# Will this change to a Trainium2 kernel pass its check?

The kernel runs 3 model parts in a row (swinl, vae, smol135) on the 8 cores of one Trainium2 chip. It is written with Tile and Bass and kept as a source tree under src/, which a build step joins into one file. The check builds it, runs it in the instruction-level simulator with the race detector on, and compares the outputs with a reference. The source before the change passes.

## The change

~~~diff
--- a/src/common/arena.py
+++ b/src/common/arena.py
@@ -4,7 +4,7 @@
 CONST = [
     ("c_tab32", F, 428), ("c_tab16", B, 256), ("c_ones", B, 128), ("c_ones32", F, 128), ("c_eps", F, 3),
     ("c_rows0", B, 128), ("c_vec0", F, 6), ("c_rows1", B, 128), ("c_vec1", F, 88), ("c_edge", F, 2),
-    ("v_xs", B, 118, 4), ("v_st1", F, 8, 8), ("v_st2", F, 8, 8), ("v_st3", F, 8, 8), ("d_rt", F, 2, 2, 2),
+    ("v_xs", B, 118, 4), ("v_st1", F, 8, 8), ("v_st2", F, 8, 8), ("v_st3", F, 8, 8), ("d_rt", F, 2, 2, 2), ("d_x1all", F, 8, 10),
 ]
 ATT = [
     ("s_x", B, 3, 768), ("s_h", B, 3, 768), ("s_ht", B, 6, 320), ("s_wq", B, 6, 384), ("s_wk", B, 6, 384), ("s_wv", B, 6, 384),
@@ -37,9 +37,9 @@
 UP = [(f"s_wup{c}", B, 6, 768) for c in range(4)]
 UP_NEXT = [
     ("v_hn", B, 8, 512), ("v_p", B, 768), ("v_mx", F, 4), ("v_rec", F, 112), ("v_pt", B, 8, 112), ("v_ph", B, 4, 112), ("v_mix", B, 4, 112), ("v_yt", B, 4, 96), ("v_yo", B, 512),
-    ("d_wd", B, 2, 576), ("d_raw", B, 256), ("d_swap", B, 256), ("d_rs", F, 1), ("d_h2", B, 5, 32), ("d_sq2", B, 5, 32), ("d_vnew", B, 3, 2, 64), ("d_sc", F, 12, 36), ("d_e", B, 12, 36), ("d_qa", F, 3, 18), ("d_qr", B, 2, 9, 2), ("d_kr", B, 3, 2),
+    ("d_wd", B, 2, 576), ("d_raw", B, 192), ("d_swap", B, 192), ("d_rs", F, 1), ("d_h2", B, 5, 32), ("d_sq2", B, 5, 32), ("d_vnew", B, 3, 2, 64), ("d_sc", F, 12, 36), ("d_e", B, 12, 36), ("d_qa", F, 3, 18), ("d_qr", B, 2, 9, 2), ("d_kr", B, 3, 2),
     ("d_nx", F, 18), ("d_mx", B, 18), ("d_m18", F, 1), ("d_dg", B, 18), ("d_mb", F, 18), ("d_es", F, 18), ("d_rec", F, 18), ("d_un", F, 18, 2), ("d_mix", B, 2, 9),
-    ("d_x", B, 5, 2), ("d_sq", B, 80), ("d_r", F, 32), ("d_h", B, 80), ("d_x1", F, 5, 2), ("d_x1all", F, 8, 10),
+    ("d_x", B, 5, 2), ("d_sq", B, 80), ("d_r", F, 32), ("d_h", B, 80), ("d_x1", F, 5, 2),
     ("d_hid", B, 32), ("d_gs", F, 32), ("d_us", F, 32), ("d_parts", F, 8, 80), ("d_tot", F, 80), ("d_y2", B, 80), ("d_yo", B, 640),
 ]
 DOWN = [(f"s_wdn{c}", B, 6, 768) for c in range(4)]
--- a/src/smol135/attn.py
+++ b/src/smol135/attn.py
@@ -10,11 +10,12 @@
     h, squares = project.tokens(m, y1, there, m.xin, m.fills)
     yt = attend.save(m, y1, there)
     last = keys.flip(m, range(7, keys.UNITS), (4, 6), ("dve", "dve"), h)
-    raw, swap, vnew = project.project(m, (1, 0), h, squares)
-    save_y1 = vae_rows.run(m, 2, yt)
+    raw, swap, values = project.project(m, (1, 0, 2), h, squares)
+    save_y1 = vae_rows.run(m, 3, yt)
     mlp.later_down(m, hidden, 12, 18)
     e = rope.run(m, (7, 0), raw, swap)
     S.preload_act_table_set("exp_and_others")
+    vnew = project.values(m, 2, values)
     rows = [save_y1()]
     e = scores.scores(m, 1, 4, e, *last)
     st.wait("act", mlp.later_down(m, hidden, 18, HIDDEN))
@@ -23,7 +24,7 @@
     halves = scores.softmax(m, 1, (6, 0), e)
     rows.insert(0, save_y0())
     sent = exchange.to_first(m, rows)
-    e = mix.mix(m, 3, 7, halves, vnew, *m.loads["vn"])
+    e = mix.mix(m, 2, 7, halves, vnew, *m.loads["vn"])
     x1 = mix.out(m, 6, e, *m.loads["wo"])
     st.wait("pool", x1)
     for send in exchange.sends(m):
--- a/src/smol135/config.py
+++ b/src/smol135/config.py
@@ -1,5 +1,5 @@
 PAIRS, BLOCKS, HEADS, FEATS = 6, 11, 9, 5
 EPS = 1e-6
 COLS = 6
-GROUPS = ((0, 256), (256, 512), (512, 768), (768, 960))
+WIDE = 192
 
--- a/src/smol135/keys.py
+++ b/src/smol135/keys.py
@@ -8,7 +8,7 @@
     st.wait("pe", *there)
     for unit, bank, engine in zip(units, banks, on):
         a, b = 8 * unit, min(8 * unit + 8, PAIRS * BLOCKS)
-        st.wait("pe", *m.loads["kn"][a // BLOCKS : (b - 1) // BLOCKS + 1])
+        st.wait("pe", *m.loads["kn"][a // (3 * BLOCKS) : (b - 1) // (3 * BLOCKS) + 1])
         ps, e = pipes.flips(m, bank, [flat[:, t, :] for t in range(a, b)])
         keys = flat[:, a:b, :].rearrange("p t k -> p (t k)")
         st.wait(engine, e)
--- a/src/smol135/plan.py
+++ b/src/smol135/plan.py
@@ -1,17 +1,12 @@
-def cache(m, n, pairs):
+def cache(m, n):
     t, src = (m.d.kn if n == "k" else m.d.vn), m.ins[f"smol135_{n}_past"]
-    return [(t[:, j].rearrange("p t d -> p (t d)"), src[j // 3, j % 3, :, :].rearrange("(p t) d -> p (t d)", p=128)) for j in pairs]
+    return [(t[:, 3 * b : 3 * b + 3].rearrange("p h t d -> p h (t d)"), src[b, :, :, :].rearrange("h (p t) d -> p h (t d)", p=128)) for b in range(2)]
 def tall(m, view, n):
     src = m.ins["smol135_" + n]
     return [(view[:, 0:4, :], src[0:512, :].rearrange("(k p) o -> p k o", p=128)), (view[0:64, 4, :], src[512:576, :])]
 def projections(m):
-    w, out = m.d.w3, []
-    groups = w[:, :, 0:768].rearrange("p k (g c) -> p k g c", g=3)
-    for name, cols, n in (("w_q", slice(0, 192), 192), ("w_k", slice(192, 256), 64)):
-        src = m.ins["smol135_" + name]
-        out += [(groups[:, 0:4, g, cols], src[0:512, n * g : n * g + n].rearrange("(k p) c -> p k c", p=128)) for g in range(3)]
-        out += [(groups[0:64, 4, :, cols], src[512:576, :].rearrange("p (g c) -> p g c", g=3))]
-    return out + tall(m, w[:, :, 768:960], "w_v")
+    w = m.d.w3
+    return tall(m, w[:, :, 0:576], "w_q") + tall(m, w[:, :, 576:768], "w_k") + tall(m, w[:, :, 768:960], "w_v")
 def out(m):
     return [(m.d.wo[0:64, :, :], m.ins["smol135_w_o"][:, :].rearrange("(h d) o -> d h o", d=64))]
 def mlp(m):
--- a/src/smol135/prep.py
+++ b/src/smol135/prep.py
@@ -1,7 +1,7 @@
 def run(m):
     d, st, G = m.d, m.st, m.nc.gpsimd
     st.wait("pool", m.up3, m.conv2)
-    fills = [(d.sc[:, 11, :], -1e30)] + [(t[:], 0.0) for t in (d.vnew, d.kr, d.qr, d.h2, d.sq2, d.raw, d.swap, d.x, d.x1, d.parts)]
+    fills = [(d.sc[:, 11, :], -1e30)] + [(t[:], 0.0) for t in (d.vnew, d.kr, d.qr, d.h2, d.sq2, d.x, d.x1, d.parts)]
     fills += [(t[64:128, 4, :], 0.0) for t in (d.wg, d.wu)]
     for view, value in fills:
         if view.shape[0] < 128:
--- a/src/smol135/project.py
+++ b/src/smol135/project.py
@@ -1,6 +1,6 @@
 from src.common.api import ALU, COPY, SQRT, ds
 from src.common.consts import column
-from src.smol135.config import FEATS, GROUPS
+from src.smol135.config import FEATS, WIDE
 from src.vae.config import N
 def tokens(m, y1, *there):
     d, st, V = m.d, m.st, m.nc.vector
@@ -16,8 +16,8 @@
     rows = lambda bank, g, n: m.bank[bank][32 * g : 32 * g + 32, 0:n]
     st.wait("pe", h, *m.loads["w3"])
     for k in range(FEATS):
-        for g, (a, b) in enumerate(GROUPS):
-            i = P.matmul(rows(banks[0], g, b - a), lhsT=d.h2[:, k, :], rhs=d.w3[:, k, a:b], start=k == 0, stop=k == FEATS - 1)
+        for g in range(4):
+            i = P.matmul(rows(banks[0], g, WIDE), lhsT=d.h2[:, k, :], rhs=d.w3[:, k, WIDE * g : WIDE * g + WIDE], start=k == 0, stop=k == FEATS - 1)
     done = st.pe(i)
     st.wait("pe", squares)
     for k in range(FEATS):
@@ -26,12 +26,18 @@
     st.wait("act", st.pe(i))
     st.wait("dve", st.act(S.activation(out=d.rs[:], in_=m.bank[banks[1]][:, 0:1], func=SQRT, scale=1.0 / 576, bias=m.c.eps[:, 1:2])))
     st.wait("act", done, st.dve(V.reciprocal(d.rs[:], d.rs[:])))
-    raw = st.act(S.activation(out=d.raw[:, 0:192], in_=m.bank[banks[0]][:, 0:192], func=COPY, scale=d.rs[:]))
-    raw = st.act(S.activation(out=d.raw[0:96, 192:256], in_=m.bank[banks[0]][0:96, 192:256], func=COPY, scale=d.rs[0:96]))
+    for k in range(FEATS):
+        i = P.matmul(rows(banks[2], 0, WIDE), lhsT=d.h2[:, k, :], rhs=d.w3[:, k, 4 * WIDE : 5 * WIDE], start=k == 0, stop=k == FEATS - 1)
+    values = st.pe(i)
+    raw = st.act(S.activation(out=d.raw[:], in_=m.bank[banks[0]][:, 0:WIDE], func=COPY, scale=d.rs[:]))
     st.wait("dve", raw)
-    halves = lambda t: t[0:96, :].rearrange("p (h c i) -> p h c i", c=2, i=32)
+    halves = lambda t: t[:].rearrange("p (h c i) -> p h c i", c=2, i=32)
     for c in range(2):
         i = V.tensor_copy(halves(d.swap)[:, :, c, :], halves(d.raw)[:, :, 1 - c, :])
     swap = st.dve(i)
-    return raw, swap, st.dve(V.tensor_copy(d.vnew[:2, :, 0, :], d.raw[96:98, 0:192].rearrange("p (h i) -> p h i", i=64)))
+    return raw, swap, values
+def values(m, bank, there):
+    st, d = m.st, m.d
+    st.wait("act", there)
+    return st.act(m.nc.scalar.activation(out=d.vnew[:2, :, 0, :], in_=m.bank[bank][0:2, 0:WIDE].rearrange("p (h i) -> p h i", i=64), func=COPY, scale=d.rs[0:2]))
 
--- a/src/smol135/rope.py
+++ b/src/smol135/rope.py
@@ -1,11 +1,12 @@
 from src.common.api import ALU, COPY
 def turn(m, bank, src):
-    by_group = m.c.eye.rearrange("p (g c) -> p g c", c=32)[:, 0:3, 0:2]
-    by_token = by_group.rearrange("p g b -> p b g")
+    by_token = m.c.eye.rearrange("p (g c) -> p c g", c=32)[:, 0:2, 0:3]
     out = m.bank[bank][:, 0:20].rearrange("p (b h) -> p b h", b=2)
     for n, (rows, cols) in enumerate((((64, 128), (0, 64)), ((0, 128), (0, 128)), ((0, 128), (64, 192)), ((0, 64), (128, 192)))):
         m.nc.tensor.matmul(out[rows[0] : rows[1], :, n : n + 7 : 3], lhsT=src[:, cols[0] : cols[1]], rhs=by_token, start=True, stop=True)
-    return m.st.pe(m.nc.tensor.matmul(m.bank[bank][0:64, 20:26], lhsT=src[:, 192:256], rhs=by_group, start=True, stop=True))
+    for h in range(3):
+        i = m.nc.tensor.matmul(m.bank[bank][0:64, 20 + 2 * h : 22 + 2 * h], lhsT=src[:, 64 * h : 64 * h + 64], rhs=m.c.eye[:, 96:98], start=True, stop=True)
+    return m.st.pe(i)
 def run(m, banks, raw, swap):
     d, st, V, S, turned = m.d, m.st, m.nc.vector, m.nc.scalar, []
     for src, bank, there in ((d.raw, banks[0], raw), (d.swap, banks[1], swap)):
--- a/src/vae/first.py
+++ b/src/vae/first.py
@@ -7,7 +7,7 @@
 def run(m):
     v, st, V, S, P = m.v, m.st, m.nc.vector, m.nc.scalar, m.nc.tensor
     st.wait("sp", m.sent1)
-    m.loads["kn"] = m.stream.send(decode_plan.cache(m, "k", range(6)), depth=4)
+    m.loads["kn"] = m.stream.send(decode_plan.cache(m, "k"), depth=4)
     V.memset(v.s1[:, :, XS : XS + 1], 0.0)
     m.tail = st.dve(V.memset(m.d.w3[64:128, 4, :], 0.0))
     V.memset(v.s2[:, :, XS - 1 : XS], 0.0)
--- a/src/vae/queries.py
+++ b/src/vae/queries.py
@@ -11,7 +11,7 @@
     st.wait("sp", m.conv2, *((m.got[f"h{r}"], 2) for r in range(8)))
     m.loads["v"], m.loads["o"] = ([e] for e in m.stream.send(plan.attention(m, "v", "o")))
     m.loads["w3"] = m.stream.send(decode_plan.projections(m))
-    m.loads["vn"] = m.stream.send(decode_plan.cache(m, "v", range(6)))
+    m.loads["vn"] = m.stream.send(decode_plan.cache(m, "v"))
     m.loads["wo"], m.loads["mlp"] = m.stream.send(decode_plan.out(m)), m.stream.send(decode_plan.mlp(m))
     V.memset(v.one[0:1, :], 1.0)
     bias = st.dve(V.tensor_copy(v.bk[:], column(m, "vae_b_k", n=4)))
~~~

## Review

The diff moves d_x1all in memory, and passes banks 1, 0 and 2 to project.project. This look opens the start of src/smol135/project.py, named by the diff: what do tokens and the head of project wait for, and which banks do they write?

~~~text
$ cat -n src/smol135/project.py | sed -n '1,40p'
1	from src.common.api import ALU, COPY, SQRT, ds
2	from src.common.consts import column
3	from src.smol135.config import FEATS, GROUPS
4	from src.vae.config import N
5	def tokens(m, y1, *there):
6	    d, st, V = m.d, m.st, m.nc.vector
7	    st.wait("dve", *there)
8	    mine = ds(m.pid_dve * 2 + N, 2)
9	    V.tensor_tensor(out=d.x[:, 0:4, :], in0=y1[:, :, mine], in1=m.v.xin[:, :, mine], op=ALU.add)
10	    st.wait("dve", st.dve(V.tensor_tensor(out=d.x[0:64, 4, :], in0=y1[0:64, 0, mine], in1=m.v.xin[0:64, 0, mine], op=ALU.add)))
11	    gain = column(m, "smol135_g_a", n=FEATS).unsqueeze(2).broadcast_to([128, FEATS, 2])
12	    h = st.dve(V.tensor_tensor(out=d.h2[:, :, 0:2], in0=d.x[:], in1=gain, op=ALU.mult))
13	    return h, st.dve(V.tensor_tensor(out=d.sq2[:, :, 0:2], in0=d.x[:], in1=d.x[:], op=ALU.mult))
14	def project(m, banks, h, squares):
15	    d, st, V, S, P = m.d, m.st, m.nc.vector, m.nc.scalar, m.nc.tensor
16	    rows = lambda bank, g, n: m.bank[bank][32 * g : 32 * g + 32, 0:n]
17	    st.wait("pe", h, *m.loads["w3"])
18	    for k in range(FEATS):
19	        for g, (a, b) in enumerate(GROUPS):
20	            i = P.matmul(rows(banks[0], g, b - a), lhsT=d.h2[:, k, :], rhs=d.w3[:, k, a:b], start=k == 0, stop=k == FEATS - 1)
21	    done = st.pe(i)
22	    st.wait("pe", squares)
23	    for k in range(FEATS):
24	        for g in range(4):
25	            i = P.matmul(rows(banks[1], g, 1), lhsT=d.sq2[:, k, :], rhs=m.c.ones[:, 0:1], start=k == 0, stop=k == FEATS - 1)
26	    st.wait("act", st.pe(i))
27	    st.wait("dve", st.act(S.activation(out=d.rs[:], in_=m.bank[banks[1]][:, 0:1], func=SQRT, scale=1.0 / 576, bias=m.c.eps[:, 1:2])))
28	    st.wait("act", done, st.dve(V.reciprocal(d.rs[:], d.rs[:])))
29	    raw = st.act(S.activation(out=d.raw[:, 0:192], in_=m.bank[banks[0]][:, 0:192], func=COPY, scale=d.rs[:]))
30	    raw = st.act(S.activation(out=d.raw[0:96, 192:256], in_=m.bank[banks[0]][0:96, 192:256], func=COPY, scale=d.rs[0:96]))
31	    st.wait("dve", raw)
32	    halves = lambda t: t[0:96, :].rearrange("p (h c i) -> p h c i", c=2, i=32)
33	    for c in range(2):
34	        i = V.tensor_copy(halves(d.swap)[:, :, c, :], halves(d.raw)[:, :, 1 - c, :])
35	    swap = st.dve(i)
36	    return raw, swap, st.dve(V.tensor_copy(d.vnew[:2, :, 0, :], d.raw[96:98, 0:192].rearrange("p (h i) -> p h i", i=64)))
~~~

Lines 9-13 of project.py order d.x with a DVE wait and write h2 and sq2. Lines 18-30 put products in banks[0], square sums in banks[1]. The diff adds banks[2]=2 and shifts vae_rows.run to 3, so src/smol135/attn.py, from the diff, is next: who else uses banks 0 to 3 around these calls, and in what order?

~~~text
$ cat -n src/smol135/attn.py | sed -n '1,60p'
1	from src.common import exchange
2	from src.common.api import COPY
3	from src.smol135 import keys, mix, project, rope, scores
4	from src.swinl import mlp, out
5	from src.swinl.config import HIDDEN
6	from src.vae import attend
7	from src.vae import rows as vae_rows
8	def run(m, y1, there, hidden):
9	    d, st, S = m.d, m.st, m.nc.scalar
10	    h, squares = project.tokens(m, y1, there, m.xin, m.fills)
11	    yt = attend.save(m, y1, there)
12	    last = keys.flip(m, range(7, keys.UNITS), (4, 6), ("dve", "dve"), h)
13	    raw, swap, vnew = project.project(m, (1, 0), h, squares)
14	    save_y1 = vae_rows.run(m, 2, yt)
15	    mlp.later_down(m, hidden, 12, 18)
16	    e = rope.run(m, (7, 0), raw, swap)
17	    S.preload_act_table_set("exp_and_others")
18	    rows = [save_y1()]
19	    e = scores.scores(m, 1, 4, e, *last)
20	    st.wait("act", mlp.later_down(m, hidden, 18, HIDDEN))
21	    yb = st.act(S.activation(out=m.s.yb[:].rearrange("p f t -> p (f t)"), in_=m.bank[mlp.LATER[0]][:, 0:384], func=COPY))
22	    save_y0 = out.rows(m, mlp.LATER[0], m.s.yob, [m.s.yb[:, f, :] for f in range(6)], yb, on="act")
23	    halves = scores.softmax(m, 1, (6, 0), e)
24	    rows.insert(0, save_y0())
25	    sent = exchange.to_first(m, rows)
26	    e = mix.mix(m, 3, 7, halves, vnew, *m.loads["vn"])
27	    x1 = mix.out(m, 6, e, *m.loads["wo"])
28	    st.wait("pool", x1)
29	    for send in exchange.sends(m):
30	        send.to_all(d.x1all[:, send.r, :], d.x1[:].rearrange("p f b -> p (f b)"), m.got["x1"])
31	    return rows, sent
~~~

The diff's arena hunk shrinks d_raw and d_swap and moves d_x1all to CONST; this look at src/common/arena.py asks: how are offsets assigned, what lies beside or over the moved tiles, and is there space?

~~~text
$ cat -n src/common/arena.py | sed -n '1,80p'
1	from src.common.api import BF16, F32, U8
2	SBUF_BYTES = 207 * 1024
3	B, F = BF16, F32
4	CONST = [
5	    ("c_tab32", F, 428), ("c_tab16", B, 256), ("c_ones", B, 128), ("c_ones32", F, 128), ("c_eps", F, 3),
6	    ("c_rows0", B, 128), ("c_vec0", F, 6), ("c_rows1", B, 128), ("c_vec1", F, 88), ("c_edge", F, 2),
7	    ("v_xs", B, 118, 4), ("v_st1", F, 8, 8), ("v_st2", F, 8, 8), ("v_st3", F, 8, 8), ("d_rt", F, 2, 2, 2),
8	]
9	ATT = [
10	    ("s_x", B, 3, 768), ("s_h", B, 3, 768), ("s_ht", B, 6, 320), ("s_wq", B, 6, 384), ("s_wk", B, 6, 384), ("s_wv", B, 6, 384),
11	    ("s_bias0", B, 4, 576), ("s_bias1", B, 4, 576), ("s_bias2", B, 4, 576), ("s_bv", B, 384),
12	    ("s_qt", B, 3, 320), ("s_qz", B, 3, 4, 320), ("s_kt", B, 3, 320), ("s_v", B, 3, 384), ("s_p", B, 15, 384), ("s_mx", F, 32),
13	    ("s_pt", B, 4, 2, 1024), ("s_ln", F, 320), ("s_rec", F, 2, 320), ("s_st", F, 3, 2, 6), ("s_mv", F, 3, 2), ("s_rs", F, 6), ("s_gb16", B, 2, 6), ("s_gb", F, 2, 6),
14	]
15	CONVS = [("v_wc1", B, 4, 3, 512), ("v_wc2", B, 4, 3, 512)]
16	CONVS_NEXT = [("d_wo", B, 9, 576), ("d_wg", B, 5, 192), ("d_wu", B, 5, 192)]
17	ATT_NEXT = [
18	    ("v_wk", B, 4, 512), ("v_wkt", B, 4, 512), ("v_wq", B, 4, 512), ("v_wv", B, 4, 512), ("v_wo", B, 4, 512),
19	    ("d_kn", B, 6, 11, 128), ("d_vn", B, 6, 11, 128), ("v_ht", B, 8, 4, 96), ("v_xin", F, 4, 112),
20	]
21	BACK_FIRST = [("s_wo", B, 6, 768)]
22	BACK_NEXT = [
23	    ("v_s1", B, 4, 119), ("v_s2", B, 4, 118), ("v_ct", B, 512), ("v_b2", B, 512), ("v_st2l", F, 24), ("v_st3l", F, 24), ("v_m2", F, 4, 2), ("v_sum2", F, 8), ("v_sum3", F, 8),
24	    ("v_mom", F, 8), ("v_d", F, 4), ("v_sd", F, 4), ("v_ng", F, 4), ("v_sc", F, 4), ("v_sh", F, 4), ("v_h", B, 4, 96), ("v_h8", B, 4, 16), ("v_qt", B, 4, 112), ("v_q2", B, 4, 112),
25	    ("v_row", B, 112), ("v_bk", B, 4), ("v_one", B, 384),
26	]
27	MIXED = [
28	    ("s_mix0", B, 320), ("s_mix1", B, 320), ("s_mix2", B, 320), ("s_ma0", B, 2, 100), ("s_ma1", B, 2, 100), ("s_ma2", B, 2, 100), ("s_mb", B, 3, 2, 64),
29	    ("s_xo", B, 768), ("s_xob", B, 768), ("s_bo", B, 768), ("s_h2", B, 768),
30	]
31	MIXED_NEXT = [("d_w3", B, 5, 960)]
32	BACK = [
33	    ("s_bd", B, 768), ("s_h2b", B, 768), ("s_h2t", B, 6, 100), ("s_h2tb", B, 6, 64),
34	    ("s_x1", B, 2, 768), ("s_x1b", B, 2, 768), ("s_hid", B, 24, 100), ("s_hidb", B, 24, 64), ("s_st2", F, 2, 6), ("s_mv2", F, 2), ("s_rs2", F, 2), ("s_nb2", F, 1),
35	    ("s_st2b", F, 2, 6), ("s_mv2b", F, 2), ("s_rs2b", F, 1), ("s_xr", B, 2, 100), ("s_yb", B, 6, 64), ("s_yo", B, 768), ("s_yob", B, 768), ("s_st1", F, 24), ("s_m2", F, 4, 2), ("s_sum", F, 8), ("s_nil", F, 8),
36	]
37	UP = [(f"s_wup{c}", B, 6, 768) for c in range(4)]
38	UP_NEXT = [
39	    ("v_hn", B, 8, 512), ("v_p", B, 768), ("v_mx", F, 4), ("v_rec", F, 112), ("v_pt", B, 8, 112), ("v_ph", B, 4, 112), ("v_mix", B, 4, 112), ("v_yt", B, 4, 96), ("v_yo", B, 512),
40	    ("d_wd", B, 2, 576), ("d_raw", B, 256), ("d_swap", B, 256), ("d_rs", F, 1), ("d_h2", B, 5, 32), ("d_sq2", B, 5, 32), ("d_vnew", B, 3, 2, 64), ("d_sc", F, 12, 36), ("d_e", B, 12, 36), ("d_qa", F, 3, 18), ("d_qr", B, 2, 9, 2), ("d_kr", B, 3, 2),
41	    ("d_nx", F, 18), ("d_mx", B, 18), ("d_m18", F, 1), ("d_dg", B, 18), ("d_mb", F, 18), ("d_es", F, 18), ("d_rec", F, 18), ("d_un", F, 18, 2), ("d_mix", B, 2, 9),
42	    ("d_x", B, 5, 2), ("d_sq", B, 80), ("d_r", F, 32), ("d_h", B, 80), ("d_x1", F, 5, 2), ("d_x1all", F, 8, 10),
43	    ("d_hid", B, 32), ("d_gs", F, 32), ("d_us", F, 32), ("d_parts", F, 8, 80), ("d_tot", F, 80), ("d_y2", B, 80), ("d_yo", B, 640),
44	]
45	DOWN = [(f"s_wdn{c}", B, 6, 768) for c in range(4)]
46	STRETCHES = (((CONST,),), ((ATT,), (((CONVS,), (CONVS_NEXT,)), ATT_NEXT)), ((BACK_FIRST,), (BACK_NEXT,)), ((MIXED,), (MIXED_NEXT,)), ((BACK,),), ((UP,), (UP_NEXT,)), ((DOWN,),))
47	class Owner:
48	    def __init__(self, used):
49	        self._used, self._named = used, {}
50	    def name(self, name, value, *tensors):
51	        self._named[name] = value, tensors
52	    def __getattr__(self, name):
53	        value, tensors = self._named[name]
54	        for t in tensors:
55	            self._used[t.name] = t
56	        return value
57	class Banks(list):
58	    def __init__(self, banks, used):
59	        super().__init__(banks)
60	        self._used = used
61	    def __getitem__(self, n):
62	        bank = super().__getitem__(n)
63	        self._used[bank.name] = bank
64	        return bank
65	def size(entry):
66	    n = 4 if entry[1] == F32 else 2
67	    for d in entry[2:]:
68	        n *= d
69	    return -(-n // 32) * 32
70	def draw(m, stack):
71	    nc = m.nc
72	    stack.enter_context(nc.sbuf_tensor("arena", [128, SBUF_BYTES], U8))
73	    base = nc.sbuf_base - SBUF_BYTES
74	    m.used, m.placed = {}, {}
75	    for owner in "csvd":
76	        setattr(m, owner, Owner(m.used))
77	    def lay(entries, at):
78	        for e in entries:
79	            t = nc.alloc_sbuf_tensor_at(e[0], [128, *e[2:]], e[1], offset=base + at)
80	            getattr(m, e[0][0]).name(e[0][2:], t, t)
~~~

In attn.py, attend.save at line 11 yields yt, which went only to vae_rows at line 14 with bank 2. arena.py adds 320 bytes to CONST; placement is still open. Hazards named: bank 2 written before its readers finish, bank 3 versus rows and mix, dropped raw/swap fills, load-list indexes, DMA order, vnew order, arena size. What does src/vae/attend.py do with bank 2?

~~~text
$ cat -n src/vae/attend.py | sed -n '1,80p'
1	from src.common import pipes, softmax
2	from src.common.api import ALU, BF16, COPY, IDENT
3	from src.common.consts import column
4	from src.swinl import mlp
5	from src.vae.config import ALL, N, TILES
6	SCORES, ROWS, TURNED, SUMS, HERE, VALUES, OUT = (1, 2), (0, 3, 4, 6), (7, 1), 2, (0, 3, 4, 6), (7, 1, 2, 0), 3
7	def rows_of_h(m, n):
8	    v = m.v
9	    ps, e = pipes.flips(m, ROWS[n], [v.ht[:, r, k, :] for r in (2 * n, 2 * n + 1) for k in range(4)])
10	    return e, v.hn[:N, 2 * n : 2 * n + 2, :].rearrange("p r c -> p (r c)"), ps
11	def run(m, q2, hidden):
12	    v, st, V, S, P = m.v, m.st, m.nc.vector, m.nc.scalar, m.nc.tensor
13	    mlp.later_down(m, hidden, 0, 12)
14	    S.preload_act_table_set("exp_and_others")
15	    st.wait("pe", *q2)
16	    scores, best = [m.bank[b][:ALL, 0:384] for b in SCORES], []
17	    for c, ps in enumerate(scores):
18	        P.matmul(ps, lhsT=v.row[0:1, :], rhs=v.one[0:1, :], start=True, stop=False, skip_group_check=True)
19	        for r in range(4 * c, 4 * c + 4):
20	            st.wait("pe", (m.got[f"h{r}"], 2))
21	            for k in range(TILES):
22	                i = P.matmul(ps[:, 96 * (r % 4) : 96 * (r % 4) + 96], lhsT=v.q2[:, k, :], rhs=v.ht[:, r, k, :], start=False, stop=k == TILES - 1, skip_group_check=True)
23	        st.wait("dve", st.pe(i))
24	        best.append(softmax.neg_max(V, v.mx[:ALL, c : c + 1], ps))
25	    st.wait("dve", st.dve(best[1]))
26	    top = st.dve(V.tensor_tensor(out=v.mx[:ALL, 2:3], in0=v.mx[:ALL, 0:1], in1=v.mx[:ALL, 1:2], op=ALU.min))
27	    st.wait("pe", hidden[15])
28	    rows, turned = [], [rows_of_h(m, n) for n in range(4)]
29	    for e, out, ps in turned[:2]:
30	        st.wait("dve", e)
31	        rows.append(st.dve(V.tensor_copy(out, ps)))
32	    st.wait("act", top)
33	    for c in range(2):
34	        e = st.act(softmax.exp(S, v.p[:ALL, 384 * c : 384 * c + 384], scores[c], v.mx[:ALL, 2:3]))
35	        st.wait("pe", e)
36	        ps = m.bank[TURNED[c]][:N, 0 : 2 * ALL].bitcast(BF16)
37	        for t in range(4):
38	            i = P.transpose(out=ps[:, ALL * t : ALL * t + ALL], in_=v.p[:ALL, N * (4 * c + t) : N * (4 * c + t) + N], identity=m.c.eye[:ALL, :ALL])
39	        st.wait("dve", st.pe(i))
40	        pt = st.dve(V.tensor_copy(v.pt[:N, 4 * c : 4 * c + 4, :].rearrange("p t q -> p (t q)"), ps))
41	        rows.append(pt)
42	    for n in (2, 3):
43	        e, out, ps = turned[n]
44	        st.wait("act", e)
45	        rows.append(st.act(S.activation(out=out, in_=ps, func=COPY)))
46	    st.wait("pe", *rows)
47	    sums = m.bank[SUMS][:, 0:ALL]
48	    for t in range(8):
49	        i = P.matmul(sums, lhsT=m.c.ones[:N, :], rhs=v.pt[:N, t, :], start=t == 0, stop=t == 7)
50	    st.wait("dve", st.pe(i))
51	    rec = st.dve(V.reciprocal(v.rec[:], sums))
52	    here, ph = [m.bank[b][:, 0:ALL] for b in HERE], []
53	    for c in range(TILES):
54	        for t in range(8):
55	            i = P.matmul(here[c], lhsT=v.hn[:N, t, 128 * c : 128 * c + 128], rhs=v.pt[:N, t, :], start=t == 0, stop=t == 7)
56	        st.wait("dve", st.pe(i), rec)
57	        ph.append(st.dve(V.tensor_tensor(out=v.ph[:, c, :], in0=here[c], in1=v.rec[:], op=ALU.mult)))
58	    st.wait("pe", *m.loads["v"])
59	    spots, mix = [m.bank[b][:, 0:ALL] for b in VALUES], []
60	    for o, e in enumerate(pipes.dense_by_input(m, spots, v.wv, v.ph, ph)):
61	        b = column(m, "vae_b_v", o)
62	        st.wait(("dve", "act")[o % 2], e)
63	        if o % 2 == 0:
64	            mix.append(st.dve(V.tensor_scalar(out=v.mix[:, o, :], in0=spots[o], scalar1=b, scalar2=None, op0=ALU.add)))
65	        else:
66	            mix.append(st.act(S.activation(out=v.mix[:, o, :], in_=spots[o], func=IDENT, bias=b)))
67	    st.wait("pe", *m.loads["o"])
68	    S.preload_act_table_set("sqrt_and_others")
69	    out = m.bank[OUT][:, 0 : TILES * ALL].rearrange("p (k t) -> p k t", k=TILES)
70	    return out, pipes.dense_by_input(m, [out[:, o, :] for o in range(TILES)], v.wo, v.mix, mix)[-1]
71	def save(m, out, there):
72	    m.st.wait("dve", there)
73	    return m.st.dve(m.nc.vector.tensor_tensor(out=m.v.yt[:], in0=out[:, :, 0:N], in1=m.v.xin[:, :, 0:N], op=ALU.add))
~~~

The attn.py lines show the banks passed in this one function, not those taken in other files. This grep over src/ follows the diff's names: where do LATER, raw, swap, x1all, vnew, w3, kn and vn get set or used, and where are stream.send and the loads consumed?

~~~text
$ grep -rnE 'LATER|GROUPS|x1all|d\.(raw|swap|vnew|w3|kn|vn)\b|loads\[|def send|attend\.|fills|vae_rows|got\["x1|fpe_|later_down' src
src/swinl/mlp.py:6:LATER = (5, 6, 7)
src/swinl/mlp.py:42:        st.wait("pe", *(h2t if u == 0 else x1[u - 2 : u - 1] if u in (2, 3) else done[u - 4 : u - 3] if u >= 4 else ()), *m.loads["up", u // 6])
src/swinl/mlp.py:49:            st.wait("pe", done[u - 2], *m.loads["down", (u - 2) // 6])
src/swinl/mlp.py:60:    m.st.wait("pe", *m.loads["rest"])
src/swinl/mlp.py:70:        i = up(m, u, m.bank[LATER[u // 8]][:, 64 * (u % 8) : 64 * (u % 8) + 64], s.h2tb, start=u % 8 == 0)
src/swinl/mlp.py:77:        out.append(gelu(m, u, m.bank[LATER[u // 8]][:, 64 * (u % 8) : 64 * (u % 8) + 64], m.s.hidb))
src/swinl/mlp.py:79:def later_down(m, hidden, a, b):
src/swinl/mlp.py:81:    spots = [m.bank[LATER[0]][:, 64 * f : 64 * f + 64] for f in range(6)]
src/swinl/plan.py:31:        m.loads[name, n] = m.stream.send((up if name == "up" else down)(m, n))
src/swinl/back.py:20:    m.loads["c1"] = m.stream.send(vae_plan.conv(m, m.v.wc1, "c1"))
src/swinl/back.py:21:    m.loads["k"] = m.stream.send(vae_plan.attention(m, "k"))
src/swinl/back.py:22:    m.loads["c2"] = m.stream.send(vae_plan.conv(m, m.v.wc2, "c2"), depth=4)
src/vae/first.py:10:    m.loads["kn"] = m.stream.send(decode_plan.cache(m, "k", range(6)), depth=4)
src/vae/first.py:12:    m.tail = st.dve(V.memset(m.d.w3[64:128, 4, :], 0.0))
src/vae/first.py:22:    done = pipes.conv(m, spots, v.wc1, v.s1, [(e, w) for e, w in zip(there, m.loads["c1"])])
src/vae/queries.py:12:    m.loads["v"], m.loads["o"] = ([e] for e in m.stream.send(plan.attention(m, "v", "o")))
src/vae/queries.py:13:    m.loads["w3"] = m.stream.send(decode_plan.projections(m))
src/vae/queries.py:14:    m.loads["vn"] = m.stream.send(decode_plan.cache(m, "v", range(6)))
src/vae/queries.py:15:    m.loads["wo"], m.loads["mlp"] = m.stream.send(decode_plan.out(m)), m.stream.send(decode_plan.mlp(m))
src/vae/queries.py:20:    st.wait("pe", *h, m.xin, m.yo, *m.loads["q"])
src/vae/fold.py:4:    st.wait("pe", m.h2tb, *m.loads["k"])
src/vae/attend.py:13:    mlp.later_down(m, hidden, 0, 12)
src/vae/attend.py:58:    st.wait("pe", *m.loads["v"])
src/vae/attend.py:67:    st.wait("pe", *m.loads["o"])
src/vae/second.py:11:    m.loads["rest"] = m.stream.send(layer1.down_rest(m), depth=4)
src/vae/second.py:12:    m.loads["q"] = m.stream.send(plan.attention(m, "q"), depth=4)
src/vae/second.py:21:    done = pipes.conv(m, spots, v.wc2, v.s2, [(e, w) for e, w in zip(there, m.loads["c2"])])
src/schedule.py:45:    m.fills = decode_prep.run(m)
src/schedule.py:48:    rows, sent = decode_attn.run(m, *attend.run(m, q2, hidden), hidden)
src/common/arena.py:42:    ("d_x", B, 5, 2), ("d_sq", B, 80), ("d_r", F, 32), ("d_h", B, 80), ("d_x1", F, 5, 2), ("d_x1all", F, 8, 10),
src/common/arena.py:97:    m.d.name("kt", m.d.kn, m.d.kn)
src/common/stream.py:8:    def send(self, loads, small=(), sem=None, depth=RING):
src/common/consts.py:70:    m.late, m.late_act = (m.latesem, 16 * len(loads)), loads[:ON_ACT]
src/common/consts.py:71:    return loads[ON_ACT:]
src/common/exchange.py:40:def sends(m):
src/smol135/mix.py:15:            lhs = d.vn[:, j, t, :] if t < BLOCKS else d.vnew[:, j % 3, :, :].rearrange("p c i -> p (c i)")
src/smol135/config.py:4:GROUPS = ((0, 256), (256, 512), (512, 768), (768, 960))
src/smol135/mlp.py:10:    x, h, sq = d.x1all[:].rearrange("p r (f b) -> p r f b", b=2), by_core(d.h[:]), by_core(d.sq[:])
src/smol135/mlp.py:13:    st.wait("dve", (m.got["x1"], 16))
src/smol135/mlp.py:23:    st.wait("pe", weighted, *m.loads["mlp"])
(68 lines in all)
~~~

attend.py shows bank 2 read on DVE at lines 51 and 64, its mix events passed to the out product at 70, and OUT in bank 3 read at 73. Grep shows vnew read in src/smol135/mix.py line 15. Does mix.py write bank 2 before ACT has finished reading the value sums there, and how does it index vn loads?

~~~text
$ cat -n src/smol135/mix.py | sed -n '1,50p'
1	from src.common.api import ALU, X
2	from src.smol135.config import BLOCKS, COLS, FEATS, HEADS, PAIRS
3	def mix(m, values, sums, halves, *there):
4	    d, st, V, P = m.d, m.st, m.nc.vector, m.nc.tensor
5	    total = m.bank[sums][:, 32:68]
6	    st.wait("pe", *there)
7	    for t in range(BLOCKS + 1):
8	        if t % 6 == 0:
9	            st.wait("pe", halves[t // 6])
10	        if t == 6:
11	            for n in range(BLOCKS + 1):
12	                i = P.matmul(total, lhsT=m.c.ones[:], rhs=d.e[:, n, :], start=n == 0, stop=n == BLOCKS)
13	            added = st.pe(i)
14	        for j in range(PAIRS):
15	            lhs = d.vn[:, j, t, :] if t < BLOCKS else d.vnew[:, j % 3, :, :].rearrange("p c i -> p (c i)")
16	            i = P.matmul(m.bank[values][:, COLS * j : COLS * j + COLS], lhsT=lhs, rhs=d.e[:, t, COLS * j : COLS * j + COLS], start=t + j == 0, stop=t == BLOCKS, skip_group_check=True)
17	    done = st.pe(i)
18	    st.wait("dve", added)
19	    st.wait("dve", st.dve(V.tensor_reduce(out=d.es[:], in_=total.rearrange("p (j c) -> p j c", c=2), axis=X, op=ALU.add)))
20	    st.wait("dve", st.dve(V.reciprocal(d.rec[:], d.es[:])))
21	    st.wait("dve", done)
22	    st.wait("dve", st.dve(V.tensor_tensor(out=d.un[:], in0=m.bank[values][:, 0:36].rearrange("p (j c) -> p j c", c=2), in1=d.rec[:].unsqueeze(2).broadcast_to([128, 18, 2]), op=ALU.mult)))
23	    return st.dve(V.tensor_tensor(out=d.mix[0:64].rearrange("p b h -> p (b h)"), in0=d.un[0:64, :, 0], in1=d.un[64:128, :, 1], op=ALU.add))
24	def out(m, bank, *there):
25	    d, st, V, P = m.d, m.st, m.nc.vector, m.nc.tensor
26	    st.wait("pe", *there)
27	    for f in range(FEATS):
28	        n = 128 if f < 4 else 64
29	        for h in range(HEADS):
30	            i = P.matmul(m.bank[bank][:n, 2 * f : 2 * f + 2], lhsT=d.wo[0:64, h, 128 * f : 128 * f + n], rhs=d.mix[0:64, :, h], start=h == 0, stop=h == HEADS - 1)
31	    st.wait("dve", st.pe(i))
32	    V.tensor_tensor(out=d.x1[:, 0:4, :].rearrange("p f b -> p (f b)"), in0=m.bank[bank][:, 0:8], in1=d.x[:, 0:4, :].rearrange("p f b -> p (f b)"), op=ALU.add)
33	    return st.dve(V.tensor_tensor(out=d.x1[:64, 4, :], in0=m.bank[bank][:64, 8:10], in1=d.x[:64, 4, :], op=ALU.add))
~~~

The diff changes how many transfers stream.send carries and their shapes. src/common/stream.py line 8 was printed by the grep: how are queues, semaphores and ring depth shared, and what must the returned list hold?

~~~text
$ cat -n src/common/stream.py | sed -n '1,60p'
1	RING = 8
2	class Stream:
3	    def __init__(self, m):
4	        self.m, self.n = m, 0
5	        self.ring = [m.tc.alloc_semaphore(f"stream_{k}") for k in range(RING)]
6	    def event(self, i):
7	        return self.ring[i % RING], 16 * (i // RING + 1)
8	    def send(self, loads, small=(), sem=None, depth=RING):
9	        q, st, each, out = self.m.nc.sync, self.m.st, -(-len(small) // max(len(loads), 1)), []
10	        for k, (view, src) in enumerate(loads):
11	            st.wait("sp", *(self.event(self.n - d) for d in (RING, depth) if self.n >= d))
12	            q.dma_start(out=view, in_=src).then_inc(self.ring[self.n % RING], 16)
13	            out.append(self.event(self.n))
14	            self.n += 1
15	            for small_view, src in small[each * k : each * k + each]:
16	                q.dma_start(out=small_view, in_=src).then_inc(sem, 16)
17	        return out
18	def cut(view, src, pieces):
19	    n = view.shape[1] // pieces
20	    return [(view[:, n * k : n * k + n], src[:, n * k : n * k + n]) for k in range(pieces)]
~~~

The previous grep was cut at 40 of 68 lines and did not show vae rows. attn.py line 14 passes a bank and yt to vae_rows.run, and the scores, rope and exchange steps follow. Which lines in src/vae/rows.py set waits and take banks?

~~~text
$ grep -rnE 'wait\("(pe|act|dve)"|bank|def ' src/vae/rows.py
4:def run(m, bank, yt):
6:    ps = m.bank[bank][:N, 0:256].bitcast(BF16)
7:    st.wait("pe", yt)
~~~

attn.py hands h to keys.flip, and the diff shows keys.flip taking its kn waits from m.loads itself and changes the load-list slice there. src/smol135/keys.py, named by the diff: do all flip calls wait for the right half of kn after the slice by three pairs?

~~~text
$ cat -n src/smol135/keys.py | sed -n '1,40p'
1	from src.common import pipes
2	from src.common.api import COPY
3	from src.smol135.config import BLOCKS, PAIRS
4	UNITS = -(-PAIRS * BLOCKS // 8)
5	def flip(m, units, banks, on, *there):
6	    d, st, out = m.d, m.st, []
7	    flat = d.kn[:].rearrange("p j t k -> p (j t) k")
8	    st.wait("pe", *there)
9	    for unit, bank, engine in zip(units, banks, on):
10	        a, b = 8 * unit, min(8 * unit + 8, PAIRS * BLOCKS)
11	        st.wait("pe", *m.loads["kn"][a // BLOCKS : (b - 1) // BLOCKS + 1])
12	        ps, e = pipes.flips(m, bank, [flat[:, t, :] for t in range(a, b)])
13	        keys = flat[:, a:b, :].rearrange("p t k -> p (t k)")
14	        st.wait(engine, e)
15	        out.append(st.dve(m.nc.vector.tensor_copy(keys, ps)) if engine == "dve" else st.act(m.nc.scalar.activation(out=keys, in_=ps, func=COPY)))
16	    return out
~~~

mix.py line 6 makes PE wait its extra events, vnew and vn among them, before bank writes at 16; stream.py lines 11-13 return one event per transfer; keys.py line 11 as the diff changes it fits two loads; rows.py line 7 waits yt. Who in src/smol135 touches raw, swap, rs, x1all, vnew, kn loads and banks in the remaining files?

~~~text
$ grep -rnE 'd\.(raw|swap|rs|x1all|vnew|kt|h2)\b|m\.bank\[|keys\.flip|"kn"|S\.activation|st\.wait' src/smol135
src/smol135/mix.py:5:    total = m.bank[sums][:, 32:68]
src/smol135/mix.py:6:    st.wait("pe", *there)
src/smol135/mix.py:9:            st.wait("pe", halves[t // 6])
src/smol135/mix.py:15:            lhs = d.vn[:, j, t, :] if t < BLOCKS else d.vnew[:, j % 3, :, :].rearrange("p c i -> p (c i)")
src/smol135/mix.py:16:            i = P.matmul(m.bank[values][:, COLS * j : COLS * j + COLS], lhsT=lhs, rhs=d.e[:, t, COLS * j : COLS * j + COLS], start=t + j == 0, stop=t == BLOCKS, skip_group_check=True)
src/smol135/mix.py:18:    st.wait("dve", added)
src/smol135/mix.py:19:    st.wait("dve", st.dve(V.tensor_reduce(out=d.es[:], in_=total.rearrange("p (j c) -> p j c", c=2), axis=X, op=ALU.add)))
src/smol135/mix.py:20:    st.wait("dve", st.dve(V.reciprocal(d.rec[:], d.es[:])))
src/smol135/mix.py:21:    st.wait("dve", done)
src/smol135/mix.py:22:    st.wait("dve", st.dve(V.tensor_tensor(out=d.un[:], in0=m.bank[values][:, 0:36].rearrange("p (j c) -> p j c", c=2), in1=d.rec[:].unsqueeze(2).broadcast_to([128, 18, 2]), op=ALU.mult)))
src/smol135/mix.py:26:    st.wait("pe", *there)
src/smol135/mix.py:30:            i = P.matmul(m.bank[bank][:n, 2 * f : 2 * f + 2], lhsT=d.wo[0:64, h, 128 * f : 128 * f + n], rhs=d.mix[0:64, :, h], start=h == 0, stop=h == HEADS - 1)
src/smol135/mix.py:31:    st.wait("dve", st.pe(i))
src/smol135/mix.py:32:    V.tensor_tensor(out=d.x1[:, 0:4, :].rearrange("p f b -> p (f b)"), in0=m.bank[bank][:, 0:8], in1=d.x[:, 0:4, :].rearrange("p f b -> p (f b)"), op=ALU.add)
src/smol135/mix.py:33:    return st.dve(V.tensor_tensor(out=d.x1[:64, 4, :], in0=m.bank[bank][:64, 8:10], in1=d.x[:64, 4, :], op=ALU.add))
src/smol135/mlp.py:10:    x, h, sq = d.x1all[:].rearrange("p r (f b) -> p r f b", b=2), by_core(d.h[:]), by_core(d.sq[:])
src/smol135/mlp.py:13:    st.wait("dve", (m.got["x1"], 16))
src/smol135/mlp.py:17:    st.wait("pe", squares)
src/smol135/mlp.py:19:        i = P.matmul(m.bank[0][:, 0:N], lhsT=m.c.ones[:], rhs=sq[:, :, k, :], start=k == 0, stop=k == FEATS - 1)
src/smol135/mlp.py:20:    st.wait("act", st.pe(i))
src/smol135/mlp.py:21:    e = st.act(S.activation(out=d.r[:, 0:N], in_=m.bank[0][:, 0:N], func=SQRT, scale=1.0 / 576, bias=m.c.eps[:, 1:2]))
src/smol135/mlp.py:23:    st.wait("pe", weighted, *m.loads["mlp"])
src/smol135/mlp.py:28:                i = P.matmul(m.bank[(1, 4)[n]][:96, N * j : N * j + N], lhsT=w[:, k, 96 * j : 96 * j + 96], rhs=h[:, :, k, :], start=k == 0, stop=k == FEATS - 1)
src/smol135/mlp.py:30:    st.wait("dve", e)
src/smol135/mlp.py:31:    st.wait("dve", st.dve(V.reciprocal(d.r[:, N : 2 * N], d.r[:, 0:N])), done[0])
src/smol135/mlp.py:34:    e = st.dve(V.tensor_tensor(out=two(d.gs[:96, :]), in0=two(m.bank[1][:96, 0 : 2 * N]), in1=inverse, op=ALU.mult))
src/smol135/mlp.py:35:    st.wait("act", e)
src/smol135/mlp.py:36:    gate = st.act(S.activation(out=d.gs[:96, :], in_=d.gs[:96, :], func=SILU))
src/smol135/mlp.py:37:    st.wait("dve", done[1])
src/smol135/mlp.py:38:    e = st.dve(V.tensor_tensor(out=two(d.us[:96, :]), in0=two(m.bank[4][:96, 0 : 2 * N]), in1=inverse, op=ALU.mult))
src/smol135/mlp.py:39:    st.wait("dve", gate, e)
src/smol135/mlp.py:41:    st.wait("pe", e)
src/smol135/mlp.py:45:            i = P.matmul(m.bank[3][:n, N * f : N * f + N], lhsT=d.wd[:96, j, 128 * f : 128 * f + n], rhs=d.hid[:96, N * j : N * j + N], start=j == 0, stop=j == 1)
src/smol135/mlp.py:46:    st.wait("dve", st.pe(i))
src/smol135/mlp.py:47:    V.tensor_copy(d.parts[:, 0, 0:64], m.bank[3][:, 0:64])
src/smol135/mlp.py:48:    return st.dve(V.tensor_copy(d.parts[:64, 0, 64:80], m.bank[3][:64, 64:80]))
src/smol135/mlp.py:51:    st.wait("pool", share(m))
src/smol135/mlp.py:58:    st.wait("dve", exchange.over(m))
src/smol135/mlp.py:61:        st.wait("dve", st.dve(V.tensor_tensor(out=out, in0=d.parts[:, 0:half, :], in1=d.parts[:, half : 2 * half, :], op=ALU.add)))
src/smol135/mlp.py:63:    st.wait("pe", st.dve(V.tensor_tensor(out=f_r_b(d.y2[:]), in0=f_r_b(d.tot[:]), in1=d.x1all[:].rearrange("p r (f b) -> p f r b", b=2), op=ALU.add)))
(91 lines in all)
~~~

The grep of rows.py showed the yt wait at line 7 but not the reader of the bank. This look at src/vae/rows.py asks: what does the returned call do with the transposed rows from bank 3?

~~~text
$ cat -n src/vae/rows.py | sed -n '1,30p'
1	from src.common.api import BF16
2	from src.swinl.out import save_rows
3	from src.vae.config import N, TILES
4	def run(m, bank, yt):
5	    v, st = m.v, m.st
6	    ps = m.bank[bank][:N, 0:256].bitcast(BF16)
7	    st.wait("pe", yt)
8	    for k in range(TILES):
9	        i = m.nc.tensor.transpose(out=ps[:, 128 * k : 128 * k + 128], in_=v.yt[:, k, :], identity=m.c.eye)
10	    turned = st.pe(i)
11	    return lambda: save_rows(m, v.yo[:N, :], ps, turned)
~~~

The arena lines printed so far end before placement finishes. With CONST grown by 320 bytes and every later stretch shifted, lines 80 onward of src/common/arena.py, the file in the diff, are to show: how are alternatives laid, and is there a limit or a check on the total?

~~~text
$ cat -n src/common/arena.py | sed -n '76,125p'
76	        setattr(m, owner, Owner(m.used))
77	    def lay(entries, at):
78	        for e in entries:
79	            t = nc.alloc_sbuf_tensor_at(e[0], [128, *e[2:]], e[1], offset=base + at)
80	            getattr(m, e[0][0]).name(e[0][2:], t, t)
81	            m.placed[t.name] = t
82	            at += size(e)
83	        return at
84	    def stretch(uses, at):
85	        end = at
86	        for use in uses:
87	            top = at
88	            for part in use:
89	                top = lay(part, top) if isinstance(part, list) else stretch(part, top)
90	            end = max(end, top)
91	        return end
92	    top = 0
93	    for uses in STRETCHES:
94	        top = stretch(uses, top)
95	    assert top <= SBUF_BYTES, top
96	    m.bank = Banks([nc.alloc_psum_tensor(f"bank{b}", [128, 512], F32) for b in range(8)], m.used)
97	    m.d.name("kt", m.d.kn, m.d.kn)
98	    for n, k in (("bias", 3), ("mix", 3), ("ma", 3), ("wup", 4), ("wdn", 4)):
99	        parts = [getattr(m.s, f"{n}{g}") for g in range(k)]
100	        m.s.name(n, parts, *parts)
~~~

Placement is settled: arena.py stacks stretches, takes the larger alternative and asserts the total at line 95. rows.py waits yt before bank 3. The engine of save_rows and the part of rope.py outside the diff were not read; the last smol135 grep was cut at 40 of 91 lines. Does the changed kernel pass the build, the race detector and the comparison?

## Verdict

1. The change makes w3 plain q|k|v in 192-column groups, moves v to bank 2 and rows to bank 3, merges loads and moves d_x1all.
2. Layout: q keeps partitions 32g and 64-column heads; k of both tokens sits at 96 and 97, which eye[:, 96:98] selects in the old (h, b) order. Raw and swap are written whole, so their zero fills are not needed.
3. Bank 2: attend.py 51 and 64 read it on DVE before the out product at 70, whose result feeds h. The ACT read of v is vnew, awaited by PE at mix.py 6 before the writes at 16.
4. Bank 3: project.py 9-10 and attend.py 73 read it on DVE; rows.py 7 waits for yt, the last of these.
5. Bank 3 later: mlp.py 45 writes it after PE waits (41) on DVE work that awaited the ACT gate (39). The save_rows engine was unread, likely ACT or DVE, so this is weighed as slightly open.
6. Fills: tokens waits for m.fills, PE waits for h, ACT waits for PE, so raw and vnew follow the fills.
7. Loads: stream.py 11-13 gives one event per transfer; 33 blocks per kn load matches the new slice.
8. Size: CONST 6048, then 87488, 9216, 10080, 23808, 36864 and 36864 give 210368, under 211968.
9. The greatest risk is bank reuse, and it likely comes out ordered.

Forecast: passes.

## The check

~~~text
tile_stack_swinl_vae_smol135.py: 43 modules, 1671 lines
Relative error of output 0 in the simulator: 3.999e-03
Relative error of output 1 in the simulator: 4.591e-03
Relative error of output 2 in the simulator: 5.478e-03
1 passed
~~~

## What the pass rests on

The check passed with all three outputs close to the reference. The choice tested is bank 3 for the transposed rows, from src/smol135/attn.py: the value sums stay in bank 2 until ACT reads them after rope.run. If the rows return to bank 2, does the detector report PE transposes against that ACT read?

The argument 3 of vae_rows.run keeps the row transposes out of bank 2. There the value sums lie from project.project until the ACT activation in project.values, called after rope.run. rows.py line 7 makes PE wait only for yt, and the ACT read waits only for the earlier PE event of the sums. With argument 2, the PE transposes write columns 0 to 255 of partitions 0 to 95, over the sums in partitions 0 and 1, with nothing that orders them after the ACT read.

~~~diff
--- a/src/smol135/attn.py
+++ b/src/smol135/attn.py
@@ -11,7 +11,7 @@
     yt = attend.save(m, y1, there)
     last = keys.flip(m, range(7, keys.UNITS), (4, 6), ("dve", "dve"), h)
     raw, swap, values = project.project(m, (1, 0, 2), h, squares)
-    save_y1 = vae_rows.run(m, 3, yt)
+    save_y1 = vae_rows.run(m, 2, yt)
     mlp.later_down(m, hidden, 12, 18)
     e = rope.run(m, (7, 0), raw, swap)
     S.preload_act_table_set("exp_and_others")
~~~

The build should succeed, and the simulator should stop with a RaceCondition on bank2 between a PE transpose from src/vae/rows.py line 9 and the ACT activation in project.values.

~~~text
tile_stack_swinl_vae_smol135.py: 43 modules, 1671 lines
Relative error of output 0 in the simulator: 3.999e-03
Relative error of output 1 in the simulator: 4.591e-03
Relative error of output 2 in the simulator: 5.568e-03
1 passed
~~~

The detector reported nothing: the rows in bank 2 passed, though the relative error of output 2 rose from 5.478e-03 to 5.568e-03. ACT's waits in rope.run likely order the ACT read after the transposes, so the values were likely overwritten within tolerance. Does removing the DVE wait for raw, now without fills, fail?

The line st.wait("dve", raw) in src/smol135/project.py orders the DVE copies into d.swap after the ACT write of d.raw. The change leaves that ACT write as the first write of d.raw, since prep.py no longer fills it with zeros. DVE last issued the reciprocal of d.rs, which ACT itself waits for before it writes d.raw, and no other DVE wait stands between that reciprocal and the copies. Without the line DVE reads d.raw while nothing orders the ACT write before it, where the memory was last s_wup's.

~~~diff
--- a/src/smol135/project.py
+++ b/src/smol135/project.py
@@ -30,7 +30,6 @@
         i = P.matmul(rows(banks[2], 0, WIDE), lhsT=d.h2[:, k, :], rhs=d.w3[:, k, 4 * WIDE : 5 * WIDE], start=k == 0, stop=k == FEATS - 1)
     values = st.pe(i)
     raw = st.act(S.activation(out=d.raw[:], in_=m.bank[banks[0]][:, 0:WIDE], func=COPY, scale=d.rs[:]))
-    st.wait("dve", raw)
     halves = lambda t: t[:].rearrange("p (h c i) -> p h c i", c=2, i=32)
     for c in range(2):
         i = V.tensor_copy(halves(d.swap)[:, :, c, :], halves(d.raw)[:, :, 1 - c, :])
~~~

The build should succeed and the simulator run should fail at the DVE copy from d.raw into d.swap, either with a RaceCondition against the ACT write or with the check's message on uninitialized or conflicting bytes of d_raw.

~~~text
tile_stack_swinl_vae_smol135.py: 43 modules, 1670 lines
E   concourse.bass_interp.WorkerFailure: Worker process crashed during simulation: 1 (exit code 1), 2 (exit code 1), 3 (exit code 1), 4 (exit code 1), 5 (exit code 1), 6 (exit code 1), 7 (exit code 1), 8 (exit code 1)
E   Worker 1 raised RuntimeError: Attempt to read data for sbuf tensor timed_kernel/d_raw_220 (id: 133) accessed memory that's potentially conflicting with
E     - timed_kernel/s_wup1_207 (debug: Some(OpDebugInfo(OpDebugInfoData { op_name: None, tensorizer_id: None, filename: Some("tile_stack_swinl_vae_smol135.py"), lineno: Some(97), bass_funcname: Some("common_arena__draw.<locals>.lay"), kernel_name: Some("test_tile_stack_swinl_vae_smol135:timed_kernel"), 
E    [len(self.mem_ids) = 168]
E   caused by RuntimeError: in instruction I-7621: OpDebugInfo(OpDebugInfoData { op_name: None, tensorizer_id: None, filename: Some("tile_stack_swinl_vae_smol135.py"), lineno: Some(536), bass_funcname: Some("smol135_project__project"), kernel_name: Some("test_tile_stack_swinl_vae_smol135:timed_kernel"), 
E   (The other workers' errors are in this exception's `raised`, and on stderr.)
1 failed
~~~

## Why

In src/smol135/project.py ACT writes all of d.raw, and DVE waits for that event before copying it into d.swap, which is written whole as well; neither needs its zero fill there. With the wait removed, the read of d_raw met bytes of s_wup1 and the run failed. The runs do not isolate the merged loads or the place of d_x1all.

The first try slipped in holding that the ACT read in project.values waits only for the PE event of the sums. ACT likely waits in rope.run for PE work issued after the transposes, though no printed line shows it. With the rows in bank 2 the check passed, and output 2's error rose to 5.568e-03.

To carry away: DVE's copies from d.raw to d.swap held with the wait for ACT's write, and failed when it was removed from the changed kernel.

Read before the verdict: src/smol135/project.py:1-40, src/smol135/attn.py:1-60, src/common/arena.py:1-80, src/vae/attend.py:1-80, src/smol135/mix.py:1-50, src/common/stream.py:1-60, src/smol135/keys.py:1-40, src/vae/rows.py:1-30, src/common/arena.py:76-125.
